# Will this change to a Trainium2 kernel pass its check?

The kernel runs 3 model parts in a row (switch, bloom560, glmedge) on the 8 cores of one Trainium2 chip. It is written with Tile and Bass and kept as a source tree under src/, which a build step joins into one file. The check builds it, runs it in the instruction-level simulator with the race detector on, and compares the outputs with a reference. The source before the change passes.

## The change

~~~diff
--- a/src/glmedge/mlp.py
+++ b/src/glmedge/mlp.py
@@ -66,7 +66,7 @@
         for m in range(FT):
             k.dve.wait(nc.tensor, hid[m // 4])
             last = nc.tensor.matmul(a.bank(BANKS[n]), a.hid3[:, m, :], a.wd3[:, m, 512 * n : 512 * n + 512], start=False, stop=m == FT - 1)
-        eng, c, copy = (nc.vector, k.dve, nc.vector.tensor_copy) if n % 2 else (nc.scalar, k.act, nc.scalar.copy)
+        eng, c, copy = (nc.scalar, k.act, nc.scalar.copy) if n % 2 else (nc.vector, k.dve, nc.vector.tensor_copy)
         pe.wait(eng, pe(last))
         c(copy((a.part3_1 if n // 2 else a.part3_0)[:, 512 * (n % 2) : 512 * (n % 2) + 512], a.bank(BANKS[n])))
         if n == 1:
@@ -78,7 +78,7 @@
     for n in range(2):
         cols, out = slice(512 * n, 512 * n + 512), a.bank(BANKS[2 * half + n])[0:16, :]
         tick = pe(nc.tensor.matmul(out, a.same16[:], parts[:, cols], start=True, stop=True))
-        eng, c, copy = (nc.vector, k.dve, nc.vector.tensor_copy) if n % 2 else (nc.scalar, k.act, nc.scalar.copy)
+        eng, c, copy = (nc.scalar, k.act, nc.scalar.copy) if n % 2 else (nc.vector, k.dve, nc.vector.tensor_copy)
         pe.wait(eng, tick)
         c(copy(y2[0:16, cols], out))
     return tick
--- a/src/switch/sections.py
+++ b/src/switch/sections.py
@@ -82,8 +82,9 @@
         queries = qkv.queries(k, 0, first_q, on_act=True)
         k.dve.wait(nc.vector, sides)
         own = qkv.own(k, 0, queries)
-        first_v = qkv.values(k, 0, qkv.project_v(k, 0, x, range(2, 4)), ones)
-        keys.append(qkv.keys(k, 1, second_k, on_act=False))
+        first_v = qkv.project_v(k, 0, x, range(2, 4))
+        keys.append(qkv.keys(k, 1, second_k, on_act=True))
+        first_v = qkv.values(k, 0, first_v, ones)
         for ticket in got_b:
             nc.vector.wait_ge(*ticket)
         k.pool.wait(nc.vector, zeros)
~~~

## Review

The change swaps the copy engines in src/glmedge/mlp.py near lines 69 and 81 and moves the value copies and second key step in src/switch/sections.py near line 85. Which waits and tickets surround the copy near line 69 in mlp.py?

~~~text
$ cat -n src/glmedge/mlp.py | sed -n '1,80p'
1	from src.common.arena import BF
2	from src.common.kernel import ACTF, ALU
3	from src.common.order import finished
4	from src.common.stream import landed
5	from src.glmedge.config import FT, KT
6	BANKS = (0, 1, 2, 7)
7	class Fold:
8	    def __init__(self, k, loaded):
9	        self.k, self.loaded, self.ticks = k, loaded, {}
10	        landed(k.nc.vector, *loaded["g"])
11	        self.gain = k.dve(k.nc.vector.tensor_copy(k.a.g3f[:], k.a.g3[:]))
12	    def multiply(self, name):
13	        k, s = self.k, self.k.nc.scalar
14	        k.dve.wait(s, self.gain)
15	        landed(s, self.loaded[name][0])
16	        w = k.a.w3g if name == "gate" else k.a.w3u
17	        self.ticks[name] = [k.act(s.activation(w[:, 0, t, :], w[:, 0, t, :], ACTF.Copy, scale=k.a.g3f[:, 0, t : t + 1])) for t in range(KT)]
18	    def add(self, name, tiles):
19	        k, v = self.k, self.k.nc.vector
20	        if 0 in tiles:
21	            landed(v, self.loaded[name][1])
22	        w = k.a.w3g if name == "gate" else k.a.w3u
23	        for t in tiles:
24	            k.act.wait(v, self.ticks[name][t])
25	            last = v.scalar_tensor_tensor(w[:, 0, t, :], w[:, 1, t, :], k.a.g3f[:, 1, t : t + 1], w[:, 0, t, :], op0=ALU.mult, op1=ALU.add)
26	        k.dve(last)
27	def turn(k):
28	    nc, a, act = k.nc, k.a, k.act
29	    ticks = []
30	    for half, bank in enumerate((5, 6)):
31	        out = a.bank(bank, dtype=BF)[:, 0:512]
32	        for t in range(4):
33	            last = nc.tensor.transpose(out[:, 128 * t : 128 * t + 128], a.x4n[:, 4 * half + t :: KT], a.ident[:])
34	        k.pe.wait(nc.scalar, k.pe(last))
35	        ticks.append(act(nc.scalar.copy(a.x4[:, 4 * half : 4 * half + 4, :], out.rearrange("p (k r) -> p k r", k=4))))
36	    return ticks
37	def gate_up(k, turned, touched):
38	    nc, a, pe, v, s, dve, act = k.nc, k.a, k.pe, k.nc.vector, k.nc.scalar, k.dve, k.act
39	    hid = a.hid3[:].rearrange("p m t -> p (m t)")
40	    ticks = []
41	    for i, w in enumerate((a.w3g, a.w3u)):
42	        for first, n in ((0, 4), (4, 2)):
43	            if first:
44	                k.dve.wait(nc.tensor, touched)
45	            for m in range(first, first + n):
46	                out = a.bank(3 + 2 * i + first // 4)[:, 128 * (m % 4) : 128 * (m % 4) + 128]
47	                for t in range(KT):
48	                    act.wait(nc.tensor, turned[i or t // 4])
49	                    last = nc.tensor.matmul(out, w[:, 0, t, 128 * m : 128 * m + 128], a.x4[:, t, :], start=t == 0, stop=t == KT - 1)
50	            tick = pe(last)
51	            pe.wait(v if i else s, tick)
52	            lo, hi = 128 * first, 128 * (first + n)
53	            if i == 0:
54	                gate = act(s.activation(a.gate3[:, lo:hi], a.bank(3 + first // 4)[:, 0 : hi - lo], ACTF.Silu))
55	            else:
56	                act.wait(v, gate)
57	                ticks.append(dve(v.tensor_tensor(hid[:, lo:hi], a.gate3[:, lo:hi], a.bank(5 + first // 4)[:, 0 : hi - lo], op=ALU.mult)))
58	    return ticks
59	def residual(k):
60	    a = k.a
61	    for n in range(4):
62	        k.nc.tensor.matmul(a.bank(BANKS[n]), a.own3[0:32, :], a.y1b[0:32, 512 * (n % 2) : 512 * (n % 2) + 512], start=True, stop=False)
63	def down(k, hid):
64	    nc, a, pe = k.nc, k.a, k.pe
65	    for n in range(4):
66	        for m in range(FT):
67	            k.dve.wait(nc.tensor, hid[m // 4])
68	            last = nc.tensor.matmul(a.bank(BANKS[n]), a.hid3[:, m, :], a.wd3[:, m, 512 * n : 512 * n + 512], start=False, stop=m == FT - 1)
69	        eng, c, copy = (nc.vector, k.dve, nc.vector.tensor_copy) if n % 2 else (nc.scalar, k.act, nc.scalar.copy)
70	        pe.wait(eng, pe(last))
71	        c(copy((a.part3_1 if n // 2 else a.part3_0)[:, 512 * (n % 2) : 512 * (n % 2) + 512], a.bank(BANKS[n])))
72	        if n == 1:
73	            finished(k, k.act, "part3_0")
74	            finished(k, k.dve, "part3_0")
75	def add_up(k, half):
76	    nc, a, pe = k.nc, k.a, k.pe
77	    parts, y2 = ((a.parts3_0, a.y2_0), (a.parts3_1, a.y2_1))[half]
78	    for n in range(2):
79	        cols, out = slice(512 * n, 512 * n + 512), a.bank(BANKS[2 * half + n])[0:16, :]
80	        tick = pe(nc.tensor.matmul(out, a.same16[:], parts[:, cols], start=True, stop=True))
~~~

Each copy in down waits on its own PE tick and, when n equals 1, lines 73 and 74 publish part3_0 on the act and dve counters after the copy. What does the rest of src/glmedge/mlp.py do with the second half and the y2 copies?

~~~text
$ cat -n src/glmedge/mlp.py | sed -n '75,130p'
75	def add_up(k, half):
76	    nc, a, pe = k.nc, k.a, k.pe
77	    parts, y2 = ((a.parts3_0, a.y2_0), (a.parts3_1, a.y2_1))[half]
78	    for n in range(2):
79	        cols, out = slice(512 * n, 512 * n + 512), a.bank(BANKS[2 * half + n])[0:16, :]
80	        tick = pe(nc.tensor.matmul(out, a.same16[:], parts[:, cols], start=True, stop=True))
81	        eng, c, copy = (nc.vector, k.dve, nc.vector.tensor_copy) if n % 2 else (nc.scalar, k.act, nc.scalar.copy)
82	        pe.wait(eng, tick)
83	        c(copy(y2[0:16, cols], out))
84	    return tick
~~~

Lines 72 to 74 of src/glmedge/mlp.py publish part3_0 on both counters whichever engine copies. What does src/switch/sections.py place before and after the changed lines 85 and 86, and which waits stand there?

~~~text
$ cat -n src/switch/sections.py | sed -n '40,119p'
40	            if i % 2:
41	                x.turn(i // 2)
42	        k.find_index()
43	        got_b = load.load_bias(k)
44	        load.load_out_projection(k)
45	        load.load_own_tokens(k)
46	        route.load_gates(k)
47	        columns.direct(k, a.gm1, "switch_g_m", 6)
48	        load.load_expert(k, "gate")
49	        load.load_expert(k, "up")
50	        x.square(4)
51	        k.dve.wait(nc.vector, gain)
52	        x.out(0, 1)
53	        x.square(5)
54	        x.rstd(2)
55	        x.out(0, 0)
56	        x.out(0, 2)
57	        landed(nc.tensor, got_w[qkv.K])
58	        first_k = qkv.project(k, qkv.K, 0, x)
59	        landed(nc.tensor, got_w[qkv.Q])
60	        first_q = qkv.project(k, qkv.Q, 0, x)
61	        x.square(6)
62	        x.square(7)
63	        x.rstd(3)
64	        for i in range(4, 8):
65	            x.scale(i)
66	            if i % 2:
67	                x.turn(i // 2)
68	        k.dve.wait(nc.gpsimd, k.dve.n)
69	        ones = k.pool(nc.gpsimd.memset(a.v1[:, :, :, 64:65], 1.0))
70	        late = constants.build(k)
71	        zeros = k.pool(nc.gpsimd.memset(a.mix1[:], 0.0))
72	        bloom_load.load_qkv(k, prepare.zero(k))
73	        bloom_load.load_vectors(k)
74	        columns.load_turned(k)
75	        keys = [qkv.keys(k, 0, first_k, on_act=True)]
76	        for b in range(3):
77	            x.out(1, b)
78	        landed(nc.tensor, got_w[qkv.V])
79	        keys[0][0].wait(nc.tensor, keys[0][1])
80	        qkv.project_v(k, 0, x, range(2))
81	        second_k = qkv.project(k, qkv.K, 1, x)
82	        queries = qkv.queries(k, 0, first_q, on_act=True)
83	        k.dve.wait(nc.vector, sides)
84	        own = qkv.own(k, 0, queries)
85	        first_v = qkv.values(k, 0, qkv.project_v(k, 0, x, range(2, 4)), ones)
86	        keys.append(qkv.keys(k, 1, second_k, on_act=False))
87	        for ticket in got_b:
88	            nc.vector.wait_ge(*ticket)
89	        k.pool.wait(nc.vector, zeros)
90	        k.pool.wait(nc.scalar, zeros)
91	        k.pool.wait(nc.tensor, late)
92	        attention.Attention(k, x, ones, {0: [*keys, (k.dve, own)], 1: [(k.act, first_v)]}).run()
93	def dispatch(k):
94	    a = k.a
95	    with section(
96	        k, "switch_dispatch",
97	        pe="ps ident selg compact xo got1 wo1 sel h1 zeros below mown mexp ones mall blocks nrowb",
98	        act="ps zeros junk_s rr h1",
99	        dve="ps gown gownf mown rank sel pos16 selg gall mall mine mexp nrow nrowb cnt ncmax row16 same16 counti gm1 gm1f val compact count comb expand h1 rr",
100	    ):
101	        route.sender(k)
102	        route.counts(k)
103	        finished(k, k.dve, "flag")
104	        constants.build_rows(k)
105	        k.dve(k.nc.vector.tensor_copy(a.gm1f[:], a.gm1[:]))
106	        outproj.begin(k)
107	        rest(k, "mix1")
108	        bloom_load.load_up(k, (0, 1))
109	        touch(k, pe="wo1", act="sent", dve="h1", bank=6, spare=5)
110	        warm(k, 6, 3)
111	        ticks = outproj.project(k)
112	        outproj.select(k, ticks)
113	        finished(k, k.act, "sent")
114	        finished(k, k.dve, "sent")
115	        route.turn(k, route.receiver(k))
116	def expert(k):
117	    nc, a = k.nc, k.a
118	    with section(
119	        k, "switch_experts",
~~~

The lines read so far call qkv.values, qkv.keys and finished without their bodies. Which files and lines of src define or call project_v, values, keys, finished, down and add_up?

~~~text
$ grep -rnE 'project_v|\bvalues\(|\bkeys\(|finished\(|\.down\(|add_up\(|residual\(' src
src/bloom560/sections.py:21:        finished(k, k.dve, "z2t")
src/bloom560/sections.py:60:        finished(k, k.dve, "own3")
src/bloom560/sections.py:62:        finished(k, k.pe, *(f"wu2_{i}" for i in range(8)))
src/bloom560/sections.py:68:        finished(k, k.act, "w3g")
src/bloom560/sections.py:70:        finished(k, k.act, "g3f", "w3u")
src/bloom560/sections.py:72:        done = mlp.down(k, gelu, late)
src/bloom560/sections.py:75:        finished(k, k.dve, *"ps st2 mv2 shift2 z3 h3t gm2f bm2f junk3 r3 strip3 w3g z4".split())
src/switch/sections.py:75:        keys = [qkv.keys(k, 0, first_k, on_act=True)]
src/switch/sections.py:80:        qkv.project_v(k, 0, x, range(2))
src/switch/sections.py:85:        first_v = qkv.values(k, 0, qkv.project_v(k, 0, x, range(2, 4)), ones)
src/switch/sections.py:86:        keys.append(qkv.keys(k, 1, second_k, on_act=False))
src/switch/sections.py:103:        finished(k, k.dve, "flag")
src/switch/sections.py:113:        finished(k, k.act, "sent")
src/switch/sections.py:114:        finished(k, k.dve, "sent")
src/switch/sections.py:137:        experts.expand(k, hid, experts.down(k, hid, tail, got_down))
src/switch/attention.py:14:        qkv.project_v(self.k, 1, self.tokens, range(2))
src/switch/attention.py:16:        self.v1 = qkv.values(self.k, 1, qkv.project_v(self.k, 1, self.tokens, range(2, 4)), self.ones)
src/switch/qkv.py:21:def keys(k, n, projected, on_act):
src/switch/qkv.py:38:def project_v(k, n, tokens, parts):
src/switch/qkv.py:46:def values(k, n, projected, ones):
src/common/order.py:16:def finished(k, counter, *names):
src/common/order.py:21:    for c in counters.values():
src/build.py:68:        self.imports = list(dict.fromkeys([m for m, _, _ in self.names.values()] + list(self.modules.values())))
src/build.py:170:    for m in LOADED.values():
src/glmedge/sections.py:14:        mlp.residual(k)
src/glmedge/sections.py:19:        mlp.down(k, mlp.gate_up(k, turned, touched))
src/glmedge/sections.py:24:        mlp.add_up(k, 0)
src/glmedge/sections.py:25:        finished(k, k.act, "y2_0")
src/glmedge/sections.py:26:        finished(k, k.dve, "y2_0")
src/glmedge/sections.py:27:        mlp.add_up(k, 1)
src/glmedge/mlp.py:59:def residual(k):
src/glmedge/mlp.py:73:            finished(k, k.act, "part3_0")
src/glmedge/mlp.py:74:            finished(k, k.dve, "part3_0")
src/glmedge/mlp.py:75:def add_up(k, half):
src/glmedge/front.py:18:    finished(k, dve, "y1b")
src/glmedge/front.py:27:    finished(k, dve, "y1b")
~~~

The grep showed that keys, project_v and values sit in src/switch/qkv.py at lines 21, 38 and 46. Which banks do they use, and on which engine and counter do they copy?

~~~text
$ cat -n src/switch/qkv.py | sed -n '1,80p'
1	import concourse.bass as bass
2	from src.common.kernel import ACTF
3	from src.switch.config import KT
4	Q, K, V = range(3)
5	def natural(half):
6	    return half.rearrange("p (i t q) -> p t q i", i=4, q=32)
7	def tiles(half, back=False):
8	    x = half.rearrange("p (t u) -> p t u", t=4)
9	    return (x[:, :, ::-1] if back else x).rearrange("p t (q i) -> p t q i", i=4)
10	def load_w(k, names):
11	    a, ins = k.a, k.ins
12	    return {m: k.stream.load(a.w_raw, a.w_raw[:, m, :, :], ins[f"switch_w_{'qkv'[m]}"][:, :].rearrange("(p k) c -> p k c", p=128)) for m in names}
13	def heads(k, m, t):
14	    return k.a.w_raw[:, m, t, bass.ds(k.half_t * 64, 128)]
15	def project(k, m, n, tokens):
16	    nc, a = k.nc, k.a
17	    for t in range(KT):
18	        tokens.wait(nc.tensor, "out", n, t)
19	        last = nc.tensor.matmul(a.bank({Q: 6, K: 2}[m] + n), heads(k, m, t), a.h1t[:, t, 512 * n : 512 * n + 512], start=t == 0, stop=t == KT - 1)
20	    return k.pe(last)
21	def keys(k, n, projected, on_act):
22	    nc, out, in_ = k.nc, tiles(k.a.k1[:, 512 * n : 512 * n + 512]), natural(k.a.bank(2 + n))
23	    eng, c, copy = (nc.scalar, k.act, nc.scalar.copy) if on_act else (nc.vector, k.dve, nc.vector.tensor_copy)
24	    k.pe.wait(eng, projected)
25	    return c, c(copy(out, in_))
26	def queries(k, n, projected, on_act):
27	    nc, out, in_ = k.nc, tiles(k.a.qf1[:, 512 * n : 512 * n + 512], back=True), natural(k.a.bank(6 + n))
28	    eng, c = (nc.scalar, k.act) if on_act else (nc.vector, k.dve)
29	    k.pe.wait(eng, projected)
30	    return c, c(eng.activation(out, in_, ACTF.Copy, scale=0.125) if on_act else eng.tensor_scalar_mul(out, in_, 0.125))
31	def own(k, n, ready):
32	    cols = slice(512 * n, 512 * n + 512)
33	    ready[0].wait(k.nc.vector, ready[1])
34	    return k.dve(k.nc.vector.tensor_scalar_mul(k.a.qa1[:, cols], k.a.qf1[:, cols], k.a.sides[:, 0:1]))
35	def shared(k):
36	    return k.dve(k.nc.vector.tensor_scalar_mul(k.a.qb1[:], k.a.qf1[:, bass.ds(k.half * 512, 512)], k.a.sides[:, 1:2]))
37	VALUES = (2, 5)
38	def project_v(k, n, tokens, parts):
39	    nc, a = k.nc, k.a
40	    for i in parts:
41	        at = 512 * n + 128 * i
42	        for t in range(KT):
43	            tokens.wait(nc.tensor, "out", n, t)
44	            last = nc.tensor.matmul(a.bank(VALUES[n])[:, 128 * i : 128 * i + 128], a.h1t[:, t, at : at + 128], heads(k, V, t), start=t == 0, stop=t == KT - 1)
45	    return k.pe(last)
46	def values(k, n, projected, ones):
47	    a, s = k.a, k.nc.scalar
48	    k.pe.wait(s, projected)
49	    k.pool.wait(s, ones)
50	    v = a.bank(VALUES[n]).rearrange("p (i c) -> p i c", i=4)
51	    for head, at in ((0, k.half_s * 64), (1, 64 - k.half_s * 64)):
52	        last = s.copy(a.v1[:, 4 * n : 4 * n + 4, head, 0:64], v[:, :, bass.ds(at, 64)])
53	    return k.act(last)
~~~

The grep put a second pair of project_v and values at lines 14 and 16 of src/switch/attention.py. Which counters do the tickets handed to Attention feed?

~~~text
$ cat -n src/switch/attention.py | sed -n '1,80p'
1	import concourse.bass as bass
2	from src.common.softmax import Units, spread
3	from src.switch import qkv
4	class Attention(Units):
5	    units = [(0, i, 1024) for i in range(8)] + [(1, i, 1024) for i in range(4)]
6	    on_dve = (1, 3, 5, 7, 9)
7	    def __init__(self, k, tokens, ones, ready):
8	        super().__init__(k)
9	        a = k.a
10	        self.key, self.v = a.k1, a.v1
11	        self.s, self.p, self.pt, self.nat, self.negm, self.rec, self.back = a.s1, a.p1, a.pt1, a.nat1, a.negm1, a.rec1, a.flip
12	        self.tokens, self.ones, self.ready = tokens, ones, ready
13	    def first_v(self):
14	        qkv.project_v(self.k, 1, self.tokens, range(2))
15	    def second_v(self):
16	        self.v1 = qkv.values(self.k, 1, qkv.project_v(self.k, 1, self.tokens, range(2, 4)), self.ones)
17	    def second_q(self):
18	        k = self.k
19	        tick = qkv.queries(k, 1, qkv.project(k, qkv.Q, 1, self.tokens), on_act=False)
20	        self.ready[4] = [(k.dve, qkv.own(k, 1, tick))]
21	    def shared_q(self):
22	        self.ready[8] = [(self.k.dve, qkv.shared(self.k))]
23	    def score(self, u):
24	        for counter, tick in self.ready.get(u, ()):
25	            counter.wait(self.k.nc.tensor, tick)
26	        super().score(u)
27	    def turn(self, u, *only):
28	        if u == 1:
29	            self.k.act.wait(self.k.nc.tensor, self.v1)
30	        super().turn(u, *only)
31	    def mix(self, u):
32	        if u == 0:
33	            self.k.act.wait(self.k.nc.tensor, self.v1)
34	        super().mix(u)
35	    def q(self, head, tile):
36	        return (self.k.a.qb1 if head else self.k.a.qa1)[:, 128 * tile : 128 * tile + 128]
37	    def bias(self, head, tile, n):
38	        table, at = (self.k.a.bias_b, 128 * (3 - tile)) if head else (self.k.a.bias_a, 128 * (7 - tile))
39	        return table[:, at : at + n]
40	    def weights(self, p, j):
41	        return p[:, 512 * (j // 4) + j % 4 : 512 * (j // 4) + 512 : 4]
42	    def sent(self, g, i, n, turned, on_act):
43	        k = self.k
44	        if g < 2:
45	            return spread(k.a.mix1[0:64, :, 64 * g : 64 * g + 64], i, n, turned)
46	        half = k.half_s if on_act else k.half
47	        return spread(Shifted(k.a.mix1[64:128, :, :], half * 64), i, n, turned)
48	    def run(self):
49	        super().run({
50	            (1, "score"): self.first_v, (2, "score"): self.second_v, (3, "score"): self.second_q, (6, "mix"): self.shared_q,
51	        })
52	class Shifted:
53	    def __init__(self, tile, at):
54	        self.tile, self.at = tile, at
55	    def __getitem__(self, key):
56	        rows, receivers, columns = key
57	        return self.tile[rows, receivers, bass.ds(self.at + columns.start, columns.stop - columns.start)]
58	    def rearrange(self, pattern, **sizes):
59	        return self.tile[:, :, bass.ds(self.at, 64)].rearrange(pattern, **sizes)
~~~

Lines 25 and 26 of src/glmedge/sections.py publish y2_0 on both counters according to the grep. Which touches and section lists surround down and add_up there?

~~~text
$ cat -n src/glmedge/sections.py | sed -n '1,60p'
1	from src.common.order import finished, section
2	from src.common.stream import rest
3	from src.common.warm import touch, warm
4	from src.glmedge import mlp
5	def feed(k):
6	    with section(
7	        k, "glm_mlp",
8	        pe="ps w3g w3u x4n x4 own3 y1b hid3 wd3 zeros ident",
9	        act="ps zeros gate3 part3_1 x4",
10	        dve="ps gate3 hid3 part3_1",
11	    ):
12	        k.nc.scalar.preload_act_table_set("silu_and_others")
13	        touched = touch(k, pe="w3g own3 y1b", act="x4 gate3 part3_0", spare=4)
14	        mlp.residual(k)
15	        warm(k, 3, 5)
16	        turned = mlp.turn(k)
17	        k.pe.wait(k.nc.sync, k.pe.n)
18	        warm(k, 3, 3)
19	        mlp.down(k, mlp.gate_up(k, turned, touched))
20	def finish(k):
21	    with section(k, "glm_sum", pe="ps same16 parts3_0 parts3_1 zeros", act="ps zeros y2_1", dve="ps y2_1"):
22	        touch(k, pe="same16", act="y2_0", spare=4)
23	        warm(k, 3, 2)
24	        mlp.add_up(k, 0)
25	        finished(k, k.act, "y2_0")
26	        finished(k, k.dve, "y2_0")
27	        mlp.add_up(k, 1)
28	        rest(k, "part3_1")
~~~

The grep placed finished at line 16 of src/common/order.py. What does it do with a counter and a tensor name, and what does the rest of that file order?

~~~text
$ cat -n src/common/order.py | sed -n '1,80p'
1	from contextlib import contextmanager
2	class Counter:
3	    def __init__(self, tc, name, engine):
4	        self.sem, self.engine, self.n = tc.alloc_semaphore(name), engine, 0
5	        self.seen = {}
6	    def __call__(self, ins, by=1):
7	        ins.then_inc(self.sem, by)
8	        self.n += by
9	        return self.n
10	    def wait(self, engine, tick):
11	        if tick > self.seen.get(engine, 0):
12	            engine.wait_ge(self.sem, tick)
13	            self.seen[engine] = tick
14	    def reset(self):
15	        self.n, self.seen = 0, {}
16	def finished(k, counter, *names):
17	    k.early.setdefault((counter.sem, counter.n), []).extend(getattr(k.a, x)[:] for x in names)
18	@contextmanager
19	def section(k, name, **uses):
20	    counters = dict(pe=k.pe, act=k.act, dve=k.dve, pool=k.pool)
21	    for c in counters.values():
22	        c.reset()
23	    k.stream.reset()
24	    k.early, done = {}, {}
25	    with k.tc.tile_critical(name=name, done=done):
26	        yield
27	        for which, names in uses.items():
28	            c = counters[which]
29	            assert c.n, (name, which)
30	            done.setdefault((c.sem, c.n), []).extend(getattr(k.a, x)[:] for x in names.split())
31	        for key, tensors in (*k.early.items(), *k.stream.done.items()):
32	            done.setdefault(key, []).extend(tensors)
~~~

Section resets counters on entry and publishes listed tiles at each final count; finished adds the named tiles at the count its counter has when it is called. The tickets of keys go to score in Attention and that class extends Units of src/common/softmax.py. Which banks does each unit's score, turn and mix use, and which engine waits stand before they overwrite banks 2, 3 and 5?

~~~text
$ cat -n src/common/softmax.py | sed -n '1,80p'
1	from src.common.arena import BF
2	from src.common.kernel import ACTF, ALU
3	from src.common.warm import warm
4	COLUMNS = (slice(0, 65), slice(65, 130))
5	def spread(half, i, n, turned):
6	    if n == 4:
7	        return [(half.rearrange("p s (b j) -> p b s j", b=2), turned.rearrange("p (b s j) -> p b s j", b=2, s=8))]
8	    pairs, at = [], 0
9	    while n:
10	        m, b, s = 2 - i % 2 if n > 1 else 1, i // 2, 4 * (i % 2)
11	        pairs.append((half[:, s : s + 4 * m, 32 * b : 32 * b + 32], turned[:, at : at + 128 * m].rearrange("p (s j) -> p s j", j=32)))
12	        i, n, at = i + m, n - m, at + 128 * m
13	    return pairs
14	class Units:
15	    key = v = s = p = pt = nat = negm = rec = back = None
16	    units = on_dve = ()
17	    def __init__(self, k):
18	        self.k, self.t, self.last = k, {}, len(self.units) - 1
19	    def wait(self, engine, *key):
20	        counter, tick = self.t[key]
21	        counter.wait(engine, tick)
22	    def place(self, u):
23	        return self.units[u][1] % 4
24	    def mixed(self, u):
25	        return (6 + u // 4 % 2 if u < self.last else 7 - u // 4 % 2), self.place(u)
26	    def halves(self, u):
27	        n = self.units[u][2] // 128
28	        mid = (n + 1) // 2 if u == self.last else n
29	        return [(i, lo, hi, bank) for i, lo, hi, bank in ((0, 0, mid, 4 + u % 2), (1, mid, n, 0)) if lo < hi]
30	    def score(self, u):
31	        k, nc, (head, tile, n) = self.k, self.k.nc, self.units[u]
32	        if u >= 2:
33	            self.wait(nc.tensor, "max", u - 2)
34	        out = k.a.bank(2 * (u % 2), 2)
35	        for x in range(0, n, 512):
36	            last = nc.tensor.matmul(out[:, x : min(n, x + 512)], self.q(head, tile), self.key[:, x : min(n, x + 512)], start=True, stop=True)
37	        self.t["score", u] = k.pe, k.pe(last)
38	    def maximum(self, u):
39	        k, v, (head, tile, n) = self.k, self.k.nc.vector, self.units[u]
40	        self.wait(v, "score", u)
41	        if u >= 2:
42	            self.wait(v, "exp", u - 2, 0)
43	        self.t["max", u] = k.dve, k.dve(v.tensor_tensor_reduce(
44	            out=self.s[:, u % 2, 0:n], in0=k.a.bank(2 * (u % 2), 2)[:, 0:n], in1=self.bias(head, tile, n), scale=-1.0, scalar=3.0e38,
45	            op0=ALU.add, op1=ALU.min, accum_out=self.negm[:, u : u + 1],
46	        ))
47	    def exp(self, u):
48	        k, s = self.k, self.k.nc.scalar
49	        self.wait(s, "max", u)
50	        if u >= 2:
51	            self.wait(s, "turn", u - 2, 0)
52	        for i, lo, hi, _ in self.halves(u):
53	            x = slice(128 * lo, 128 * hi)
54	            self.t["exp", u, i] = k.act, k.act(s.activation(self.p[:, u % 2, x], self.s[:, u % 2, x], ACTF.Exp, bias=self.negm[:, u : u + 1], scale=-1.0))
55	    def turn(self, u, only=slice(None)):
56	        k, nc = self.k, self.k.nc
57	        for i, lo, hi, bank in self.halves(u)[only]:
58	            self.wait(nc.tensor, "exp", u, i)
59	            if u >= 2:
60	                self.wait(nc.tensor, *(("max", u - 1) if i else ("copy", u - 2, 0)))
61	            for j in range(lo, hi):
62	                last = nc.tensor.transpose(k.a.bank(bank, dtype=BF)[:, 128 * (j - lo) : 128 * (j - lo) + 128], self.weights(self.p[:, u % 2, :], j), k.a.ident[:])
63	            self.t["turn", u, i] = k.pe, k.pe(last)
64	    def copy(self, u):
65	        k, nc = self.k, self.k.nc
66	        on_dve = u in self.on_dve or u == self.last
67	        eng, c, copy = (nc.vector, k.dve, nc.vector.tensor_copy) if on_dve else (nc.scalar, k.act, nc.scalar.copy)
68	        for i, lo, hi, bank in self.halves(u):
69	            self.wait(eng, "turn", u, i)
70	            if u >= 2 and not i:
71	                self.wait(eng, "mix", u - 2)
72	            self.t["copy", u, i] = c, c(copy(self.pt[:, u % 2, 128 * lo : 128 * hi], k.a.bank(bank, dtype=BF)[:, 0 : 128 * (hi - lo)]))
73	    def mix(self, u):
74	        k, nc, (bank, place), taken = self.k, self.k.nc, self.mixed(u), COLUMNS[self.units[u][0]]
75	        if u % 4 == 0 and u >= 8:
76	            self.wait(nc.tensor, "sent", u - 8)
77	        if u == self.last:
78	            self.wait(nc.tensor, "sent", u - 7)
79	        out, v, n = k.a.bank(bank)[:, 128 * place : 128 * place + 65], self.v[:].rearrange("p j h e -> p j (h e)"), self.units[u][2] // 128
80	        for i, lo, hi, _ in self.halves(u):
~~~

Both sections in src/glmedge/sections.py call touch, with act for part3_0 and y2_0, and finish names same16 for pe. The imports there name src/common/warm.py for touch and warm. What does touch emit on each engine, what ticket does it return, and what does spare mean?

~~~text
$ cat -n src/common/warm.py | sed -n '1,60p'
1	from src.common.kernel import ACTF
2	def warm(k, bank, n):
3	    out = k.a.bank(bank) if isinstance(bank, int) else bank
4	    for _ in range(n):
5	        k.nc.tensor.matmul(out, k.a.zeros[:, 0:128], k.a.zeros[:], start=True, stop=True)
6	def touch(k, pe="", act="", dve="", bank=7, spare=6):
7	    nc, column = k.nc, k.a.first_column
8	    for name in pe.split():
9	        nc.tensor.matmul(k.a.bank(bank)[0:1, 0:1], column(name), k.a.zeros[:, 0:1], start=True, stop=True)
10	    for names, eng, c, row in ((act, nc.scalar, k.act, 0), (dve, nc.vector, k.dve, 32)):
11	        cells = [column(name) for name in names.split()] + [k.a.bank(spare)[row : row + 1, 0:1]]
12	        for cell in cells:
13	            rows = slice(0, 128) if cell.shape[0] == 128 else slice(row, row + 1)
14	            last = eng.activation(cell, k.a.zeros[rows, 0:1], ACTF.Copy) if eng is nc.scalar else eng.memset(cell, 0.0)
15	        c.wait(eng, c(last))
16	    return k.dve.n
~~~

Line 14 of src/common/warm.py has ACT write a column of each act tile and line 15 has ACT and DVE each wait for their own tick, so DVE does not wait there for ACT's; add_up has DVE write y2_0 columns 0 to 511 now. What rows does first_column cover in src/common/arena.py?

~~~text
$ cat -n src/common/arena.py | sed -n '1,40p'
1	from concourse import mybir
2	BF, F32, I32 = mybir.dt.bfloat16, mybir.dt.float32, mybir.dt.int32
3	SIZE = {BF: 2, F32: 4, I32: 4}
4	BYTES = 210_944
5	W0 = 0
6	WD2, WU2, WO2, WQ2 = 0, 65_536, 131_072, 147_456
7	A0 = 158_208
8	C0 = 206_848
9	def nbytes(free, dtype):
10	    n = SIZE[dtype]
11	    for x in free:
12	        n *= x
13	    return n
14	class Arena:
15	    def __init__(self, tc, *plans):
16	        nc = tc.nc
17	        nc.alloc_sbuf_tensor("arena", [128, BYTES], mybir.dt.uint8)
18	        base = nc.sbuf_base - BYTES
19	        self.plan = {}
20	        for plan in plans:
21	            for name, (offset, free, dtype) in plan.items():
22	                assert name not in self.plan and offset % 32 == 0 and offset + nbytes(free, dtype) <= BYTES, name
23	                self.plan[name] = (offset, free, dtype)
24	                setattr(self, name, nc.alloc_sbuf_tensor_at(name, [128, *free], dtype, offset=base + offset))
25	        self.ps = nc.alloc_psum_tensor("ps", [128, 4096], F32)
26	    def first_column(self, name):
27	        column = getattr(self, name)[:]
28	        while len(column.shape) > 2:
29	            column = column[:, 0]
30	        return column[:, 0:1]
31	    def bank(self, b, n=1, dtype=F32):
32	        view = self.ps[:, 512 * b : 512 * (b + n)]
33	        return view if dtype == F32 else view.bitcast(dtype)
34	def stack(base, *items, end=BYTES):
35	    plan, at = {}, base
36	    for name, free, dtype in items:
37	        plan[name] = (at, free, dtype)
38	        at += -(-nbytes(free, dtype) // 32) * 32
39	    assert at <= end, (items[-1][0], at, end)
40	    return plan
~~~

Arena lines 26 to 30 give ACT's touch all 128 rows of y2_0 column 0, which DVE's copy to rows 0 to 15 meets. mlp.py, order.py and warm.py, read in full, show no DVE wait on act in finish. Does the check report ACT's touch of y2_0 against DVE's first copy?

## Verdict

1. The change swaps ACT and DVE in down and add_up (mlp.py 69, 81), and moves keys(1) to ACT ahead of values.
2. Attention: ACT runs queries, keys(1), values; waits on their PE ticks stay (qkv.py 24, 48). Score 0 waits for the returned act ticket, and score 1 for first_v, before PE overwrites banks 2 and 3. DVE's lost wait for second_k is covered by maximum's wait for score 0, a later PE tick (softmax.py 37, 40). No cycle appears: the ACT ticket that PE waits for at sections.py 79 is that of keys(0), which ACT issues before queries.
3. down: touch has ACT write column 0 of part3_0. DVE now copies columns 0 to 511 there, but DVE waited for the later gate tick (mlp.py 56), so this pair is ordered. part3_0 is published at both counters.
4. finish: touch(act="y2_0") has ACT write column 0 on all 128 rows (warm.py 11-14, arena.py 26-30). Line 15 makes each of ACT and DVE wait for its own tick, so DVE does not wait there for ACT's touch. Before, ACT also copied columns 0 to 511, in order behind its touch; DVE wrote columns 512 to 1023, which do not meet column 0.
5. Now DVE copies y2_0[0:16, 0:512] after a PE tick. PE waits for no act tick in touch, warm or add_up. ACT's write and DVE's write on rows 0 to 15 of column 0 are unordered. y2_1 is untouched by touch.
6. This outweighs the rest: likely a data race.

Forecast: data race.

## The check

~~~text
tile_stack_switch_bloom560_glmedge.py: 40 modules, 1743 lines
E   concourse.bass_interp.WorkerRaceCondition: Worker process crashed during simulation: 3 (exit code 1), 4 (exit code 1), 5 (exit code 1), 6 (exit code 1), 7 (exit code 1)
E   Worker 3 raised bass_rust.RaceCondition: Single-core race (core 2)
E   WRITE(timed_kernel/y2_0_245) without proper synchronization with prior op WRITE(timed_kernel/y2_0_245) which is Activation instruction #197, but this WRITE is only synchronized with Activation instructions through #196.
E   Prior Instruction I-3721 : ACT Activation wait:S[load10]>=64 out=[dt.bfloat16@timed_kernel/y2_0_245_set:[[1024, 128], [1, 1]]] in=[dt.bfloat16@timed_kernel/zeros_105_set:[[512, 128], [1, 1]], 0, 1, 0] func=ActivationFunctionType.Copy  layer=timed_kernel
E   Current Instruction I-3730 : DVE TensorCopy wait:S[load10]>=64 out=[dt.bfloat16@timed_kernel/y2_0_245_set:[[1024, 16], [1, 512]]] in=[dt.float32@ps_set:[[4096, 16], [1, 512]]]  update:S[dve]++1 layer=timed_kernel
E   Prior WRITE AP: PhysicalAccessPattern(ap=[[1024, 128], [1, 1]], offset=0, dtype=dt.bfloat16, dynamic_ap_info=None, memref='timed_kernel/y2_0_245', memsetref='timed_kernel/y2_0_245_set', shape_register=None, bass_ap=None)
E   Current WRITE AP: PhysicalAccessPattern(ap=[[1024, 16], [1, 512]], offset=0, dtype=dt.bfloat16, dynamic_ap_info=None, memref='timed_kernel/y2_0_245', memsetref='timed_kernel/y2_0_245_set', shape_register=None, bass_ap=None)
E   Shadow view of prior WRITE:1935
E   Shadow view of current WRITE:1978
E   Prior Instruction Traceback:
E     File "test_sim_stack_switch_bloom560_glmedge.py", line 1161, in test_tile_stack_switch_bloom560_glmedge
E       _rtest()
E     File "test_sim_stack_switch_bloom560_glmedge.py", line 867, in test_tile_stack_switch_bloom560_glmedge
E       _ret = tile_stack_switch_bloom560_glmedge_kernel(tc, ins, outs)
E     File "src/main.py:29, in tile_stack_switch_bloom560_glmedge_kernel
E       schedule__run(k)
E     File "src/schedule.py:33, in schedule__run
E       glmedge_sections__finish(k)
E     File "src/glmedge/sections.py:22, in glmedge_sections__finish
E       common_warm__touch(k, pe="same16", act="y2_0", spare=4)
E     File "src/common/warm.py:14, in common_warm__touch
E       last = eng.activation(cell, k.a.zeros[rows, 0:1], common_kernel__ACTF.Copy) if eng is nc.scalar else eng.memset(cell, 0.0)
E   Current Instruction Traceback:
E     File "test_sim_stack_switch_bloom560_glmedge.py", line 1161, in test_tile_stack_switch_bloom560_glmedge
E       _rtest()
E     File "test_sim_stack_switch_bloom560_glmedge.py", line 867, in test_tile_stack_switch_bloom560_glmedge
E       _ret = tile_stack_switch_bloom560_glmedge_kernel(tc, ins, outs)
E     File "src/main.py:29, in tile_stack_switch_bloom560_glmedge_kernel
E       schedule__run(k)
E     File "src/schedule.py:33, in schedule__run
E       glmedge_sections__finish(k)
E     File "src/glmedge/sections.py:24, in glmedge_sections__finish
E       glmedge_mlp__add_up(k, 0)
E     File "src/glmedge/mlp.py:83, in glmedge_mlp__add_up
E       c(copy(y2[0:16, cols], out))
E   caused by RuntimeError: in instruction I-3730: OpDebugInfo(OpDebugInfoData { op_name: None, tensorizer_id: None, filename: Some("tile_stack_switch_bloom560_glmedge.py"), lineno: Some(935), bass_funcname: Some("glmedge_mlp__add_up"), kernel_name: Some("test_tile_stack_switch_bloom560_glmedge:timed_kernel"), 
E   (The other workers' errors are in this exception's `raised`, and on stderr.)
1 failed
~~~

## Finding the cause

The check answered yes: I-3721, ACT's touch, and I-3730, DVE's copy, both write y2_0 without an order. Line 14 of warm.py already has a DVE branch by memset, which dispatch uses for h1. Does the check pass when DVE, which now copies columns 0 to 511, also does the touch?

The message names a write after write on y2_0: I-3721, ACT's activation from touch (warm.py 14, called at src/glmedge/sections.py 22), writes column 0 of 128 rows; I-3730, DVE's tensor_copy (mlp.py 83, add_up half 0), writes columns 0 to 511 of rows 0 to 15. It was synchronized with Activation instructions through #196 and the touch is #197. In warm.py line 15 makes ACT itself wait for its touch, and the wait that add_up writes for DVE is for the PE tick, which does not include ACT's touch; the wait for load10 shown on I-3730 does not include it either. The changed choice at mlp.py 81 gave n = 0, which covers column 0, to DVE. Before it, ACT did both writes in order.

~~~diff
--- a/src/glmedge/sections.py
+++ b/src/glmedge/sections.py
@@ -19,7 +19,7 @@
         mlp.down(k, mlp.gate_up(k, turned, touched))
 def finish(k):
     with section(k, "glm_sum", pe="ps same16 parts3_0 parts3_1 zeros", act="ps zeros y2_1", dve="ps y2_1"):
-        touch(k, pe="same16", act="y2_0", spare=4)
+        touch(k, pe="same16", dve="y2_0", spare=4)
         warm(k, 3, 2)
         mlp.add_up(k, 0)
         finished(k, k.act, "y2_0")
~~~

The check likely passes: DVE writes column 0 in touch, waits for that tick on its own counter, and then copies columns 0 to 511. ACT copies columns 512 to 1023, which do not meet the touched column. The engine swap stays in place.

~~~text
tile_stack_switch_bloom560_glmedge.py: 40 modules, 1743 lines
Relative error of output 0 in the simulator: 4.140e-03
Relative error of output 1 in the simulator: 6.874e-03
Relative error of output 2 in the simulator: 7.983e-03
1 passed
~~~

## Why

In finish (src/glmedge/sections.py 22), touch had ACT write column 0 of y2_0. Line 15 of src/common/warm.py makes each of ACT and DVE wait for its own tick, so DVE did not wait there for ACT's touch. The change at line 81 of src/glmedge/mlp.py gave DVE the copy to columns 0 to 511, with waits for a PE tick and load10 but none that covered the touch. The check raised RaceCondition for I-3721 and I-3730. With the touch moved to DVE and the rest of the change kept, it passed, which bears out this cause. In these versions the touch of y2_0 and the copy over its column 0 held when one engine did both, and failed when ACT touched and DVE copied without a wait covering the touch.

Read before the verdict: src/glmedge/mlp.py:1-80, src/glmedge/mlp.py:75-130, src/switch/sections.py:40-119, src/switch/qkv.py:1-80, src/switch/attention.py:1-80, src/glmedge/sections.py:1-60, src/common/order.py:1-80, src/common/softmax.py:1-80, src/common/warm.py:1-60, src/common/arena.py:1-40.
